# Will this change to a Trainium2 kernel pass its check?

The kernel runs 3 model parts in a row (eva02, sana, gemma270) on the 8 cores of one Trainium2 chip. It is written with Tile and Bass and kept as a source tree under src/, which a build step joins into one file. The check builds it, runs it in the instruction-level simulator with the race detector on, and compares the outputs with a reference. The source before the change passes.

## The change

~~~diff
--- a/src/common/env.py
+++ b/src/common/env.py
@@ -13,10 +13,10 @@
         self.vec_n = Vectors(tc, arena, "vec_n", 3392, [("e_" + n, e(n)) for n in ("g_a", "b_a", "b_q", "b_k", "b_v")])
         self.vec_a = Vectors(tc, arena, "vec_a", 1856, [("e_" + n, e(n)) for n in ("g_m", "b_m", "g_hid", "b_hid")]
                              + [("g_" + n, g(n)) for n in ("g_a", "g_a2", "g_m", "g_m2", "g_qn", "g_kn")] + [("g_" + n, g(n)[0, :]) for n in ("cos", "sin")])
-        self.vec_b = Vectors(tc, arena, "vec_b", 2624, [("s_" + n, s(n)) for n in ("g_a", "b_a", "g_m", "b_m", "b_q", "b_mup")])
+        self.vec_b = Vectors(tc, arena, "vec_b", 2624, [("s_" + n, s(n)) for n in ("g_a", "b_a", "g_m", "b_m", "b_q", "b_mup")], overlap=True)
         self.rows = RowBias(tc, arena, "rows", "rows", 0, 2496, [
-            ("e_b_down", 0, 0, e("b_down")), ("s_b_mdown", 0, 1344, s("b_mdown")), ("e_b_up", 32, 0, e("b_up")), ("s_b_v", 32, 1344, s("b_v")),
-            ("e_b_o", 64, 0, e("b_o")), ("s_b_o", 64, 1344, s("b_o")), ("e_b_gate", 96, 0, e("b_gate")), ("s_b_k", 96, 1344, s("b_k"))])
+            ("e_b_down", 0, 0, e("b_down")), ("s_b_k", 0, 1344, s("b_k")), ("e_b_up", 32, 0, e("b_up")), ("s_b_v", 32, 1344, s("b_v")),
+            ("e_b_o", 64, 0, e("b_o")), ("s_b_o", 64, 1344, s("b_o")), ("e_b_gate", 96, 0, e("b_gate")), ("s_b_mdown", 96, 1344, s("b_mdown"))])
         self.expanded = self.normed = None
         self.sems, self.norms = {}, {n: scratch(arena, n, 4160 + 256 * i) for i, n in enumerate(NORMS)}
     def sem(self, name):
--- a/src/common/vectors.py
+++ b/src/common/vectors.py
@@ -1,7 +1,7 @@
 from src.common.ops import BF16, F32
 class Vectors:
-    def __init__(self, tc, arena, name, at, entries):
-        self.nc, self.arena, self.entries, self.col, n = tc.nc, arena, entries, {}, 0
+    def __init__(self, tc, arena, name, at, entries, overlap=False):
+        self.nc, self.arena, self.entries, self.overlap, self.col, n = tc.nc, arena, entries, overlap, {}, 0
         for key, vec in entries:
             self.col[key] = n
             n += -(-vec.shape[0] // 128)
@@ -18,7 +18,10 @@
             if full:
                 queue.dma_start(out=self.rows[at:at + full, :], in_=vec[0:full * 128].rearrange("(k p) -> k p", p=128)).then_inc(self.landed, 16)
                 self.total += 16
-            if vec.shape[0] % 128:
+            if vec.shape[0] % 128 and self.overlap:
+                queue.dma_start(out=self.rows[at + full:at + full + 1, :], in_=vec[vec.shape[0] - 128:].unsqueeze(0)).then_inc(self.landed, 16)
+                self.total += 16
+            elif vec.shape[0] % 128:
                 queue.dma_start(out=self.rows[at + full:at + full + 1, 0:vec.shape[0] % 128], in_=vec[full * 128:].unsqueeze(0)).then_inc(self.landed, 16)
                 self.total += 16
     def transpose(self, s, ident, ready, bank, lane=None):
--- a/src/eva02/own_norm.py
+++ b/src/eva02/own_norm.py
@@ -25,7 +25,7 @@
     nc.sync.dma_start(out=t["x_own"][:], in_=g("x")[bass.ds(pid // 2 * 128, 128), :]).then_inc(env.sem("x_own"), 16)
     env.vec_a.load(s, nc.sync, True)
     env.rows.load(nc.sync)
-    env.vec_b.load(s, nc.sync, True)
+    env.vec_b.load(s, nc.sync, False)
 def run(env, s, t, g):
     nc, ar, c = env.nc, env.arena, env.consts
     loads(env, s, t, g)
--- a/src/sana/attend.py
+++ b/src/sana/attend.py
@@ -69,5 +69,5 @@
         src = ps[:, :, 0:128].rearrange("p j (h e) -> p j h e", h=4)
         ready.append((s.dve, s.dve.sig(nc.vector.tensor_tensor(out=out, in0=src, in1=rd.unsqueeze(3).to_broadcast([128, 3, 4, 32]), op=MULT))))
     tiles = [(t["mix_s"][:, k * 128:k * 128 + 128], ready[k // 3], None, None, t["mixT"][:, k, :]) for k in range(9)]
-    return Turner(nc, s, ar, env.consts.ident, tiles, [3, 4], bd, lanes=(s.act, s.dve)).all()
+    return Turner(nc, s, ar, env.consts.ident, tiles, [3, 4], bd, lanes=(s.act, s.act, s.dve, s.act, s.dve))
 
--- a/src/sana/config.py
+++ b/src/sana/config.py
@@ -2,9 +2,12 @@
 DEN_EPS = 1e-6
 CHUNK = 384
 TILES = 9
+HIDDEN = 1440
 HIDDEN_TILES = 12
-def width(m):
-    return 128 if m < HIDDEN_TILES - 1 else 32
+def first(m):
+    return min(m * 128, HIDDEN - 128)
+def rows(m):
+    return slice(0, 128) if m < HIDDEN_TILES - 1 else slice(96, 128)
 def cols(n):
     return slice(n * CHUNK, n * CHUNK + CHUNK)
 
--- a/src/sana/layer.py
+++ b/src/sana/layer.py
@@ -2,16 +2,24 @@
 from src.gemma270 import cache, hand
 from src.sana import attend, enter, mlp
 from src.sana.config import CHUNK, cols
+FIRST_STEPS = 4
 def attention(env, s, t):
     q = attend.query(env, s, t)
     attend.open_residual(env, s, t)
     bd = attend.gather_states(env, s, t)
     env.stream.lift("states", s, s.pe, s.pe.n)
-    mx = attend.mix(env, s, t, q, bd)
-    norm = mlp.out_projection(env, s, t, mx)
-    mlp.second_norm(env, s, t, norm)
+    norm = mlp.out_projection(env, s, t, attend.mix(env, s, t, q, bd))
+    turner, loads = mlp.second_norm(env, s, t, norm), []
+    def turn(k):
+        for i in {0: (0, 1), 1: (2,), 2: (3,), 3: (4,)}.get(k, ()):
+            turner.pair(i)
+        return [turner.got[k]]
+    p = mlp.up(env, s, t["h2T_s"], loads, (0, 1, 2), range(FIRST_STEPS), before=turn)
+    env.nc.scalar.preload_act_table_set("gelu_apprx_tanh_and_others")
+    s.hold_all(turner.got[-3:] + [(s.pe, p)], t["h2T_s"], *env.arena.pairs[0:3])
     s.uses(*(t[n] for n in ("xh_s", "hT_s", "every", "qT", "bd", "mix_s", "mixT", "rden", "y")))
     s.uses(env.consts.half, env.vec_b.cols, env.rows.tile)
+    return loads
 def enter_section(env, t, ex, loads):
     with env.lanes.section("s_enter") as s:
         enter.run(env, s, t, loads)
@@ -19,20 +27,31 @@
     env.stream.settle()
 def attention_section(env, t, ex):
     with env.lanes.section("s_attention") as s:
-        attention(env, s, t)
+        loads = attention(env, s, t)
     ex.to_partner("h2_s", t["h2T_s_par"][:], t["h2T_s"][:])
     env.stream.settle()
-def mlp_sections(env, t, ex):
+    return loads
+class KeysBetween:
+    def __init__(self, env, s, t, free):
+        self.args = (env, s, t)
+        self.take(2, free)
+    def take(self, i, free):
+        self.i, self.keys = i, cache.Keys(*self.args, i, [6, 7], free, lanes=(self.args[1].dve,))
+    def __call__(self, k):
+        if not self.keys.left and self.i == 2:
+            self.take(3, self.keys.readers())
+        if self.keys.left:
+            self.keys.group()
+def mlp_sections(env, t, ex, up):
     section, nc = env.lanes.section, env.nc
     with section("s_up") as s:
-        nc.scalar.preload_act_table_set("gelu_apprx_tanh_and_others")
-        up, down, x3 = [], [], mlp.keep_residual(env, s, t)
-        own = mlp.up(env, s, t, 0, t["h2T_s"], up, (0, 1, 2), [], False)
-        keys = x3[1:]
-        for i in (2, 3):
-            keys = cache.turn_keys(env, s, t, i, [6, 7], keys, lanes=(s.dve,))
-        par = mlp.up(env, s, t, 1, t["h2T_s_par"], up, (3, 4, 5), [x3[2]], True)
-        done = mlp.down(env, s, t, 1, down, (6, 7, 0), par, False, [own[3]] + keys)
+        down, x3 = [], mlp.keep_residual(env, s, t)
+        keys = KeysBetween(env, s, t, x3[1:])
+        own = mlp.gelu(env, s, t, 0, (0, 1, 2), mlp.up(env, s, t["h2T_s"], up, (0, 1, 2), range(FIRST_STEPS, 9), after=keys))
+        s.pe.wait(*x3[2])
+        par = mlp.gelu(env, s, t, 1, (3, 4, 5), mlp.up(env, s, t["h2T_s_par"], up, (3, 4, 5), range(9), give=True, after=keys))
+        assert keys.i == 3 and not keys.keys.left
+        done = mlp.down(env, s, t, 1, down, (6, 7, 0), par, [own[3]] + keys.keys.readers())
         for n in range(3):
             lane = (s.dve, s.act, s.dve)[n]
             lane.wait(s.pe, done[n])
@@ -46,17 +65,22 @@
     ex.to_partner("part_s", t["part_s_in"][:], t["part_s"][:])
     env.stream.settle()
     with section("s_down") as s:
-        done = mlp.down(env, s, t, 0, down, (2, 3, 4), None, True, [])
+        x, y = s.dve.sig(nc.vector.tensor_tensor(out=t["x3"][:], in0=t["x3"][:], in1=t["part_s_in"][:], op=ADD)), []
+        s.dve.wait(s.dve, x)
+        def residual(n, p):
+            s.dve.wait(s.pe, p)
+            y.append((s.dve, s.dve.sig(nc.vector.tensor_tensor(out=t["y1"][:, cols(n)], in0=t["x3"][:, cols(n)], in1=env.arena.bank(2 + n)[:, 0:CHUNK], op=ADD))))
+        def after(group, k, done):
+            if group == 0 and k == 11:
+                residual(0, done[0])
+                residual(1, done[1])
+            if group == 1 and k == 6:
+                hand.turn_last_rows(env, s, t, y[0:2], 6, [])
+        done = mlp.down(env, s, t, 0, down, (2, 3, 4), None, [], bias=True, order=((0, 1), (2,)), after=after)
         for n, _ in down:
             env.stream.give(s, n, done[2])
-        x = s.dve.sig(nc.vector.tensor_tensor(out=t["x3"][:], in0=t["x3"][:], in1=t["part_s_in"][:], op=ADD))
-        y = []
-        s.dve.wait(s.dve, x)
-        for n in range(3):
-            s.dve.wait(s.pe, done[n])
-            y.append((s.dve, s.dve.sig(nc.vector.tensor_tensor(out=t["y1"][:, cols(n)], in0=t["x3"][:, cols(n)], in1=env.arena.bank(2 + n)[:, 0:CHUNK], op=ADD))))
+        residual(2, done[2])
         s.hold(*y[2], t["y1"])
-        hand.turn_last_rows(env, s, t, y[0:2], 6, [])
         s.uses(t["x3"], t["part_s_in"], t["hidT_s"], env.rows.tile, env.consts.half, *env.arena.pairs[1:4])
     ex.swap("tokens", t["x_in"][:], t["hand"][:].rearrange("p s k b -> p s (k b)"), block=True)
     env.stream.settle()
--- a/src/sana/loads.py
+++ b/src/sana/loads.py
@@ -8,6 +8,6 @@
         out.append(Load((n, 1440), by_rows(g("w_mup"), k, k + n)))
     out += [three(g("w_mdown"), u) for u in range(3)]
     w = g("w_mdown")
-    out.append(Load((3, 1152), by_rows(w, 9, 11) + [(lambda v: v[0:32, 2], w[1408:1440, :])]))
+    out.append(Load((3, 1152), by_rows(w, 9, 11) + [(lambda v: v[96:128, 2], w[1408:1440, :])]))
     return out
 
--- a/src/sana/mlp.py
+++ b/src/sana/mlp.py
@@ -3,14 +3,21 @@
 from src.common.ops import ADD, FN
 from src.common.turn import Turner
 from src.common.warm import spin
-from src.sana.config import CHUNK, EPS, HIDDEN_TILES, cols, width
-def out_projection(env, s, t, mx):
+from src.sana.config import CHUNK, EPS, HIDDEN_TILES, cols, first, rows
+def out_projection(env, s, t, turner):
     nc, ar = env.nc, env.arena
     norm = RowNorm(env, s, "s_m", EPS)
+    turner.pair(0)
     loads = [env.stream.take(s) for _ in range(3)]
+    pair = lambda k, n: (t["mixT"][:, k, :], loads[k // 3][1][:, k % 3, cols(n)])
+    for k in range(6):
+        if k in (1, 2, 3, 4):
+            turner.pair(k)
+        s.pe.wait(*turner.got[k])
+        for n in range(3):
+            nc.tensor.matmul(ar.bank(5 + n)[:, 0:CHUNK], *pair(k, n), start=False, stop=False)
     for n in range(3):
-        pairs = [(t["mixT"][:, k, :], loads[k // 3][1][:, k % 3, cols(n)]) for k in range(9)]
-        p = s.pe.sig(accumulate(nc, s, ar.bank(5 + n)[:, 0:CHUNK], pairs, True, mx))
+        p = s.pe.sig(accumulate(nc, s, ar.bank(5 + n)[:, 0:CHUNK], [pair(k, n) for k in (6, 7, 8)], True, turner.got[6:9]))
         norm.chunk(ar.bank(5 + n)[:, 0:CHUNK], (s.pe, p))
     for n, _ in loads:
         env.stream.give(s, n, p)
@@ -21,54 +28,59 @@
     nc, ar, xh, v = env.nc, env.arena, t["xh_s"], env.vec_b
     q = [norm.apply(xh[:, cols(n)], ar.bank(5 + n)[:, 0:CHUNK]) for n in range(3)]
     tiles = [(xh[:, k * 128:k * 128 + 128], q[k // 3], v("s_g_m", k), v("s_b_m", k), t["h2T_s"][:, k, :]) for k in range(9)]
-    got = Turner(nc, s, ar, env.consts.ident, tiles, [3, 4, 0, 1, 2], lanes=(s.act, s.dve)).all()
     s.hold(*q[2], ar.pairs[2], ar.pairs[3])
-    for i, bank in enumerate((3, 4, 0, 1, 2)):
-        s.hold(*got[min(2 * i + 1, 8)], ar.pairs[bank // 2], t["h2T_s"])
+    return Turner(nc, s, ar, env.consts.ident, tiles, [3, 4], lanes=(s.act, s.dve))
 def keep_residual(env, s, t):
     out = []
     for n in range(3):
         out.append((s.act, s.act.sig(env.nc.scalar.copy(t["x3"][:, cols(n)], env.arena.bank(5 + n)[:, 0:CHUNK]))))
     s.hold(*out[2], t["x3"])
     return out
-def up(env, s, t, tile, src, loads, banks, free, give):
-    nc, ar, v, got = env.nc, env.arena, env.vec_b, []
-    for w in free:
-        s.pe.wait(*w)
-    for k in range(9):
+def up(env, s, src, loads, banks, ks, give=False, before=None, after=None):
+    nc, ar = env.nc, env.arena
+    for k in ks:
         if k % 2 == 0 and len(loads) < 5:
             loads.append(env.stream.take(s))
+        for w in before(k) if before else ():
+            s.pe.wait(*w)
         w = loads[k // 2][1][:, k % 2]
-        for m in list(range(8)) + ([11, 8, 9, 10] if k == 8 else [8, 9, 10, 11]):
-            p = width(m)
-            ps = ar.bank(banks[m // 4])[0:p, m % 4 * 128:m % 4 * 128 + 128]
-            x = nc.tensor.matmul(ps, w[:, m * 128:m * 128 + p], src[:, k, :], start=k == 0 and m % 4 == 0, stop=k == 8 and m in (3, 7, 10))
+        for m in range(HIDDEN_TILES):
+            ps = ar.bank(banks[m // 4])[:, m % 4 * 128:m % 4 * 128 + 128]
+            x = nc.tensor.matmul(ps, w[:, first(m):first(m) + 128], src[:, k, :], start=k == 0 and m % 4 == 0, stop=k == 8 and m % 4 == 3)
         n = s.pe.sig(x)
         if give and (k % 2 or k == 8):
             env.stream.give(s, loads[k // 2][0], n)
+        if after:
+            after(k)
+    return n
+def gelu(env, s, t, tile, banks, n):
+    nc, ar, v, got = env.nc, env.arena, env.vec_b, []
     s.act.wait(s.pe, n)
     for m in range(HIDDEN_TILES):
-        p = width(m)
-        ps = ar.bank(banks[m // 4])[0:p, m % 4 * 128:m % 4 * 128 + 128]
-        a = s.act.sig(nc.scalar.activation(out=t["hidT_s"][0:p, tile, m, :], in_=ps, func=FN.Gelu_apprx_tanh, bias=v("s_b_mup", m)[0:p], scale=1.0))
+        r = rows(m)
+        ps = ar.bank(banks[m // 4])[r, m % 4 * 128:m % 4 * 128 + 128]
+        a = s.act.sig(nc.scalar.activation(out=t["hidT_s"][r, tile, m, :], in_=ps, func=FN.Gelu_apprx_tanh, bias=v("s_b_mup", m)[r], scale=1.0))
         got.append((s.act, a))
     return got
-def down(env, s, t, tile, loads, banks, hid, bias, free):
+def down(env, s, t, tile, loads, banks, hid, free, bias=False, order=((0, 1, 2),), after=None):
     nc, ar, done = env.nc, env.arena, {}
     for w in free:
         s.pe.wait(*w)
     for n in range(3):
         if bias:
             env.rows.open(env.consts.ones, ar.bank(banks[n])[:, 0:CHUNK], "s_b_mdown", cols(n))
-    for k in range(HIDDEN_TILES):
-        if k % 3 == 0 and len(loads) < 4:
-            loads.append(env.stream.take(s))
-        if hid:
-            s.pe.wait(*hid[k])
-        p = width(k)
-        for n in range(3):
-            x = nc.tensor.matmul(ar.bank(banks[n])[:, 0:CHUNK], t["hidT_s"][0:p, tile, k, :], loads[k // 3][1][0:p, k % 3, cols(n)], start=not bias and k == 0, stop=k == 11)
-            if k == 11:
-                done[n] = s.pe.sig(x)
+    for g, group in enumerate(order):
+        for k in range(HIDDEN_TILES):
+            if k % 3 == 0 and len(loads) < 4:
+                loads.append(env.stream.take(s))
+            if hid:
+                s.pe.wait(*hid[k])
+            r = rows(k)
+            for n in group:
+                x = nc.tensor.matmul(ar.bank(banks[n])[:, 0:CHUNK], t["hidT_s"][r, tile, k, :], loads[k // 3][1][r, k % 3, cols(n)], start=not bias and k == 0, stop=k == 11)
+                if k == 11:
+                    done[n] = s.pe.sig(x)
+            if after:
+                after(g, k, done)
     return done
 
--- a/src/schedule.py
+++ b/src/schedule.py
@@ -22,10 +22,10 @@
     st.fence("stats")
     st.add(sana[5:7])
     st.fence("part")
-    st.add(sana[7:15])
+    st.add(sana[7:14])
+    st.add(gemma_loads.keys(g, 2))
     st.fence("states")
-    st.add(sana[15:17])
-    st.add(gemma_loads.keys(g, 2))
+    st.add(sana[14:17])
     st.add(gemma_loads.keys(g, 3))
     st.add(sana[17:])
     st.add(gemma_loads.weights(g))
@@ -37,9 +37,9 @@
         ex = exchange.Exchange(env.tc, cc)
         sana_layer.enter_section(env, t, ex, eva02_layer.run(env, t, ex))
         y0.send(ex)
-        sana_layer.attention_section(env, t, ex)
+        up = sana_layer.attention_section(env, t, ex)
         y0.store(ex)
-        sana_layer.mlp_sections(env, t, ex)
+        sana_layer.mlp_sections(env, t, ex, up)
         y1.send(ex)
         y1.store(ex)
         gemma_layer.attention_section(env, t, ex)
~~~

## Review

The first question is where the vec_a, vec_b and rows tiles lie and how src/common/env.py sets them up.

~~~text
$ cat -n src/common/env.py | sed -n '1,60p'
1	from src.common.consts import Consts
2	from src.common.lanes import Lanes
3	from src.common.norm import scratch
4	from src.common.rowbias import RowBias
5	from src.common.stream import Stream
6	from src.common.vectors import Vectors
7	NORMS = ("e_a", "e_a2", "e_m", "e_h", "e_p", "s_a", "s_m")
8	class Env:
9	    def __init__(self, tc, arena, ins):
10	        self.tc, self.arena, self.ins, self.nc = tc, arena, ins, tc.nc
11	        self.lanes, self.stream, self.consts = Lanes(tc), Stream(tc, arena), Consts(tc, arena)
12	        e, s, g = (lambda n: ins["eva02_" + n]), (lambda n: ins["sana_" + n]), (lambda n: ins["gemma270_" + n])
13	        self.vec_n = Vectors(tc, arena, "vec_n", 3392, [("e_" + n, e(n)) for n in ("g_a", "b_a", "b_q", "b_k", "b_v")])
14	        self.vec_a = Vectors(tc, arena, "vec_a", 1856, [("e_" + n, e(n)) for n in ("g_m", "b_m", "g_hid", "b_hid")]
15	                             + [("g_" + n, g(n)) for n in ("g_a", "g_a2", "g_m", "g_m2", "g_qn", "g_kn")] + [("g_" + n, g(n)[0, :]) for n in ("cos", "sin")])
16	        self.vec_b = Vectors(tc, arena, "vec_b", 2624, [("s_" + n, s(n)) for n in ("g_a", "b_a", "g_m", "b_m", "b_q", "b_mup")])
17	        self.rows = RowBias(tc, arena, "rows", "rows", 0, 2496, [
18	            ("e_b_down", 0, 0, e("b_down")), ("s_b_mdown", 0, 1344, s("b_mdown")), ("e_b_up", 32, 0, e("b_up")), ("s_b_v", 32, 1344, s("b_v")),
19	            ("e_b_o", 64, 0, e("b_o")), ("s_b_o", 64, 1344, s("b_o")), ("e_b_gate", 96, 0, e("b_gate")), ("s_b_k", 96, 1344, s("b_k"))])
20	        self.expanded = self.normed = None
21	        self.sems, self.norms = {}, {n: scratch(arena, n, 4160 + 256 * i) for i, n in enumerate(NORMS)}
22	    def sem(self, name):
23	        if name not in self.sems:
24	            self.sems[name] = self.tc.alloc_semaphore(name)
25	        return self.sems[name]
~~~

The question here is how src/common/vectors.py loads rows, counts its semaphore and transposes them, and which bytes the new overlapping row load touches.

~~~text
$ cat -n src/common/vectors.py | sed -n '1,80p'
1	from src.common.ops import BF16, F32
2	class Vectors:
3	    def __init__(self, tc, arena, name, at, entries):
4	        self.nc, self.arena, self.entries, self.col, n = tc.nc, arena, entries, {}, 0
5	        for key, vec in entries:
6	            self.col[key] = n
7	            n += -(-vec.shape[0] // 128)
8	        self.n = n
9	        self.rows = arena.place(name + "_rows", [128, 128], BF16, "consts", at + 512)
10	        self.cols = arena.place(name + "_cols", [128, 128], F32, "consts", at)
11	        self.landed, self.total = tc.alloc_semaphore(name), 0
12	    def load(self, s, queue, clear):
13	        if clear:
14	            queue.wait_ge(s.dve.sem, s.dve.sig(self.nc.vector.memset(self.rows[:], 0.0)))
15	        s.uses(self.rows)
16	        for key, vec in self.entries:
17	            at, full = self.col[key], vec.shape[0] // 128
18	            if full:
19	                queue.dma_start(out=self.rows[at:at + full, :], in_=vec[0:full * 128].rearrange("(k p) -> k p", p=128)).then_inc(self.landed, 16)
20	                self.total += 16
21	            if vec.shape[0] % 128:
22	                queue.dma_start(out=self.rows[at + full:at + full + 1, 0:vec.shape[0] % 128], in_=vec[full * 128:].unsqueeze(0)).then_inc(self.landed, 16)
23	                self.total += 16
24	    def transpose(self, s, ident, ready, bank, lane=None):
25	        lane = lane or s.dve
26	        s.pe.wait_dma(self.landed, self.total)
27	        s.pe.wait(s.dve, max(ready, s.dve.n))
28	        ps = self.arena.bank16(bank)[:, 0:self.n]
29	        n = s.pe.sig(self.nc.tensor.transpose(ps, self.rows[0:self.n, :], ident[0:self.n, 0:self.n]))
30	        lane.wait(s.pe, n)
31	        s.uses(self.rows, self.cols)
32	        self.ready = lane.sig(self.nc.scalar.copy(self.cols[:, 0:self.n], ps) if lane is s.act else self.nc.vector.tensor_copy(self.cols[:, 0:self.n], ps))
33	        return self.ready
34	    def __call__(self, key, k=0):
35	        return self.cols[:, self.col[key] + k:self.col[key] + k + 1]
~~~

The lines gave the layout: vec_b has cols at consts offset 2624 and rows at 3136 (2624 plus 512), and clear=True makes the queue wait on a DVE memset of those rows. With the change that wait goes. The weight stream is open: the change moves takes into another section and reorders entries. How does src/common/stream.py place, take, give, fence and lift?

~~~text
$ cat -n src/common/stream.py | sed -n '1,80p'
1	from src.common.arena import BF16, SLOTS, SLOT
2	class Load:
3	    def __init__(self, shape, parts):
4	        self.shape, self.parts = shape, parts
5	class Stream:
6	    def __init__(self, tc, arena):
7	        self.nc, self.arena = tc.nc, arena
8	        self.filled = [tc.alloc_semaphore(f"filled{i}") for i in range(SLOTS)]
9	        self.level = [0] * SLOTS
10	        self.slots = [arena.place(f"slot{i}", [128, SLOT // 2], BF16, "ring", i * SLOT) for i in range(SLOTS)]
11	        self.fences = {}
12	        self.loads, self.issued, self.taken, self.credit, self.target = [], 0, 0, {}, {}
13	    def add(self, loads):
14	        self.loads += loads
15	    def fence(self, name):
16	        self.fences[name] = len(self.loads)
17	    def lift(self, name, s, lane, count):
18	        del self.fences[name]
19	        self.pump(s, after=(lane, count))
20	    def slot(self, n):
21	        return self.slots[n % SLOTS]
22	    def view(self, n):
23	        shape = self.loads[n].shape
24	        size = 1
25	        for d in shape:
26	            size *= d
27	        flat = self.slot(n)[:, 0:size]
28	        if len(shape) == 1:
29	            return flat
30	        names = " ".join("abc"[:len(shape)])
31	        return flat.rearrange(f"p ({names}) -> p {names}", **dict(zip("abc", shape)))
32	    def pump(self, s, upto=None, after=None):
33	        if after:
34	            self.nc.sync.wait_ge(after[0].sem, after[1])
35	        while self.issued < min([upto or len(self.loads), len(self.loads), *self.fences.values()]):
36	            n = self.issued
37	            if n >= SLOTS:
38	                if n - SLOTS not in self.credit:
39	                    return
40	                lane, count = self.credit[n - SLOTS]
41	                if lane is not None:
42	                    self.nc.sync.wait_ge(lane.sem, count)
43	            view = self.view(n)
44	            for pick, src in self.loads[n].parts:
45	                self.nc.sync.dma_start(out=pick(view), in_=src).then_inc(self.filled[n % SLOTS], 16)
46	                self.level[n % SLOTS] += 16
47	            self.target[n] = self.level[n % SLOTS]
48	            s.hold(s.pe, max(s.pe.n, 1), self.slot(n))
49	            self.issued += 1
50	    def peek(self, n):
51	        return self.view(n)
52	    def landed(self, n):
53	        return self.filled[n % SLOTS], self.target[n]
54	    def take(self, s):
55	        n = self.taken
56	        self.taken += 1
57	        s.pe.wait_dma(self.filled[n % SLOTS], self.target[n])
58	        s.late.append((self.slot(n), lambda: n in self.credit))
59	        return n, self.view(n)
60	    def give(self, s, n, count):
61	        self.credit[n] = (s.pe, count)
62	        s.hold(s.pe, count, self.slot(n))
63	        self.pump(s)
64	    def settle(self):
65	        self.credit = {n: (None, 0) for n in self.credit}
66	def by_rows(src, k0, k1, pick=lambda v: v, cols=None, step=1):
67	    src = src[:, :] if cols is None else src[:, cols]
68	    out = []
69	    for k in range(k0, k1, step):
70	        n = min(step, k1 - k)
71	        part = src[k * 128:(k + n) * 128, :].rearrange("(k p) c -> p k c", k=n)
72	        out.append((lambda v, a=k - k0, b=k - k0 + n: pick(v)[:, a:b], part))
73	    return out
~~~

The lane counters are open: sig, wait, hold, hold_all and uses are called in new orders. What does src/common/lanes.py do for each?

~~~text
$ cat -n src/common/lanes.py | sed -n '1,80p'
1	from contextlib import contextmanager
2	class Lane:
3	    def __init__(self, eng, sem):
4	        self.eng, self.sem, self.n, self.seen = eng, sem, 0, {}
5	    def sig(self, inst):
6	        inst.then_inc(self.sem, 1)
7	        self.n += 1
8	        return self.n
9	    def wait(self, other, n):
10	        if n > self.seen.get(id(other), 0):
11	            self.seen[id(other)] = n
12	            self.eng.wait_ge(other.sem, n)
13	    def wait_dma(self, sem, n):
14	        self.eng.wait_ge(sem, n)
15	class Section:
16	    def __init__(self, nc, sems):
17	        self.pe, self.act, self.dve, self.pool = (
18	            Lane(e, s) for e, s in zip((nc.tensor, nc.scalar, nc.vector, nc.gpsimd), sems)
19	        )
20	        self.done, self.all, self.late, self.norm_read = {}, [], [], {}
21	    def hold(self, lane, n, *tensors):
22	        self.done.setdefault((lane.sem, n), []).extend(t[:] for t in tensors)
23	    def hold_all(self, waits, *tensors):
24	        for w in waits:
25	            self.hold(*w, *tensors)
26	    def uses(self, *tensors):
27	        self.all.extend(tensors)
28	    def close(self):
29	        for tensor, given in self.late:
30	            if not given():
31	                self.hold(self.pe, self.pe.n, tensor)
32	        lanes = [x for x in (self.pe, self.act, self.dve, self.pool) if x.n]
33	        for x in lanes:
34	            self.hold(x, x.n, *self.all)
35	        return self.done
36	class Lanes:
37	    def __init__(self, tc):
38	        self.tc = tc
39	        self.sets = [[tc.alloc_semaphore(f"{e}{i}") for e in ("pe", "act", "dve", "pool")] for i in range(2)]
40	        self.turn = 0
41	    @contextmanager
42	    def section(self, name):
43	        s = Section(self.tc.nc, self.sets[self.turn])
44	        self.turn ^= 1
45	        done = {}
46	        with self.tc.tile_critical(name=name, done=done):
47	            yield s
48	            done.update(s.close())
~~~

The Turner is open: the change calls pair and got from outside and gives a five-entry lanes tuple. What does src/common/turn.py do with them?

~~~text
$ cat -n src/common/turn.py | sed -n '1,60p'
1	from src.common.ops import ADD, FN, MULT
2	class Turner:
3	    def __init__(self, nc, s, arena, ident, tiles, banks, free=(), lanes=None):
4	        self.nc, self.s, self.arena, self.ident, self.tiles, self.banks = nc, s, arena, ident, tiles, banks
5	        self.got, self.readers, self.free, self.lanes = [], {}, free, lanes or (s.dve, s.act)
6	    def pair(self, i):
7	        nc, s, bank = self.nc, self.s, self.banks[i % len(self.banks)]
8	        for w in self.readers.get(bank, self.free):
9	            s.pe.wait(*w)
10	        part = self.tiles[2 * i:2 * i + 2]
11	        for j, (src, ready, *_) in enumerate(part):
12	            s.pe.wait(*ready)
13	            p = src.shape[-1]
14	            v = nc.tensor.transpose(self.arena.bank16(bank)[0:p, j * 128:j * 128 + 128], src, self.ident)
15	        n = s.pe.sig(v)
16	        lane = self.lanes[i % len(self.lanes)]
17	        lane.wait(s.pe, n)
18	        for j, (src, ready, g, b, dst) in enumerate(part):
19	            ps = self.arena.bank16(bank)[0:src.shape[-1], j * 128:j * 128 + 128]
20	            if lane is s.act:
21	                v = nc.scalar.activation(out=dst, in_=ps, func=FN.Identity, scale=g, bias=b) if g is not None else nc.scalar.copy(dst, ps)
22	            elif g is not None:
23	                v = nc.vector.tensor_scalar(out=dst, in0=ps, scalar1=g, scalar2=b, op0=MULT, op1=ADD)
24	            else:
25	                v = nc.vector.tensor_copy(dst, ps)
26	            self.got.append((lane, lane.sig(v)))
27	        self.readers[bank] = [self.got[-1]]
28	    def all(self):
29	        for i in range(-(-len(self.tiles) // 2)):
30	            self.pair(i)
31	        return self.got
~~~

The results showed: Stream.take hands out loads strictly in list order, so take order must equal add order; the Turner lane is lanes[i modulo length] and got is appended per tile. What is the order in which src/schedule.py adds loads and fences?

~~~text
$ cat -n src/schedule.py | sed -n '1,60p'
1	from src.common import exchange
2	from src.common.outputs import Gathered
3	from src.eva02 import layer as eva02_layer
4	from src.eva02 import loads as eva02_loads
5	from src.eva02 import plan as eva02_plan
6	from src.gemma270 import layer as gemma_layer
7	from src.gemma270 import loads as gemma_loads
8	from src.gemma270 import plan as gemma_plan
9	from src.sana import layer as sana_layer
10	from src.sana import loads as sana_loads
11	from src.sana import plan as sana_plan
12	def add_loads(env):
13	    e, s, g = (lambda n: env.ins["eva02_" + n]), (lambda n: env.ins["sana_" + n]), (lambda n: env.ins["gemma270_" + n])
14	    eva, sana, st = eva02_loads.loads(e), sana_loads.loads(s), env.stream
15	    st.add(eva[:1])
16	    st.fence("start")
17	    st.add(eva[1:10])
18	    st.add(gemma_loads.keys(g, 0))
19	    st.add(eva[10:])
20	    st.add(gemma_loads.keys(g, 1))
21	    st.add(sana[:5])
22	    st.fence("stats")
23	    st.add(sana[5:7])
24	    st.fence("part")
25	    st.add(sana[7:15])
26	    st.fence("states")
27	    st.add(sana[15:17])
28	    st.add(gemma_loads.keys(g, 2))
29	    st.add(gemma_loads.keys(g, 3))
30	    st.add(sana[17:])
31	    st.add(gemma_loads.weights(g))
32	def run(env, outs):
33	    add_loads(env)
34	    t = env.arena.place_all(eva02_plan.PLAN | sana_plan.PLAN | gemma_plan.plan())
35	    y0, y1 = (Gathered(env, f"y{i}", t[n], w, outs[i]) for i, (n, w) in enumerate((("y", 1024), ("y1", 1152))))
36	    with exchange.opened(env.tc, t, [y0.rows, y1.rows]) as cc:
37	        ex = exchange.Exchange(env.tc, cc)
38	        sana_layer.enter_section(env, t, ex, eva02_layer.run(env, t, ex))
39	        y0.send(ex)
40	        sana_layer.attention_section(env, t, ex)
41	        y0.store(ex)
42	        sana_layer.mlp_sections(env, t, ex)
43	        y1.send(ex)
44	        y1.store(ex)
45	        gemma_layer.attention_section(env, t, ex)
46	        gemma_layer.mlp_sections(env, t, ex, outs[2])
~~~

The take order of key weights is open from the results above, because Keys is now constructed and stepped between matmul steps. What does src/gemma270/cache.py take, give and wait for, and does it already hold a Keys class?

~~~text
$ cat -n src/gemma270/cache.py | sed -n '1,80p'
1	from src.gemma270.loads import KEY_TILES
2	def load_values(env, s, t, lane, n):
3	    nc = env.nc
4	    nc.sync.wait_ge(lane.sem, n)
5	    for b in range(2):
6	        src = env.ins["gemma270_v_past"][b, 0].rearrange("(p t) e -> p t e", p=128)
7	        for a in range(0, 17, 6):
8	            tiles = slice(a, min(a + 6, 17))
9	            nc.sync.dma_start(out=t["V"][:, b, tiles], in_=src[:, tiles]).then_inc(env.sem("values"), 16)
10	    s.uses(t["V"])
11	class Keys:
12	    def __init__(self, env, s, t, i, banks, free=(), lanes=None):
13	        self.env, self.s, self.t, self.banks, self.free, self.lanes = env, s, t, banks, free, lanes or (s.act,)
14	        self.b, self.t0, t1 = KEY_TILES[i]
15	        self.load, self.w = env.stream.take(s)
16	        self.left = [(j, a, min(a + 4, t1)) for j in range(2) for a in range(self.t0, t1, 4)]
17	        self.read, self.n = {}, 0
18	        s.uses(t["KT"])
19	    def group(self):
20	        nc, ar, s = self.env.nc, self.env.arena, self.s
21	        (j, a, z), bank, lane = self.left.pop(0), self.banks[self.n % len(self.banks)], self.lanes[self.n % len(self.lanes)]
22	        for x in self.read.get(bank, self.free):
23	            s.pe.wait(*x)
24	        for k in range(a, z):
25	            v = nc.tensor.transpose(ar.bank16(bank)[:, (k - a) * 128:(k - a) * 128 + 128], self.w[:, k - self.t0, j * 128:j * 128 + 128], self.env.consts.ident)
26	        p = s.pe.sig(v)
27	        lane.wait(s.pe, p)
28	        dst, src = self.t["KT"][:, self.b, j, a * 128:z * 128], ar.bank16(bank)[:, 0:(z - a) * 128]
29	        self.read[bank] = [(lane, lane.sig(nc.scalar.copy(dst, src) if lane is s.act else nc.vector.tensor_copy(dst, src)))]
30	        self.n += 1
31	        if not self.left:
32	            self.env.stream.give(s, self.load, p)
33	    def readers(self):
34	        return [x for r in self.read.values() for x in r]
35	def turn_keys(env, s, t, i, banks, free=(), lanes=None):
36	    keys = Keys(env, s, t, i, banks, free, lanes)
37	    while keys.left:
38	        keys.group()
39	    return keys.readers()
~~~

The index of each sana load in the stream list is open from the results above. How many entries does src/sana/loads.py make, and of which weights?

~~~text
$ cat -n src/sana/loads.py | sed -n '1,20p'
1	from src.common.stream import Load, by_rows
2	def three(w, u):
3	    return Load((3, 1152), by_rows(w, 3 * u, 3 * u + 3))
4	def loads(g):
5	    out = [three(g(n), u) for n in ("w_k", "w_v", "w_q", "w_o") for u in range(3)]
6	    for k in range(0, 9, 2):
7	        n = min(2, 9 - k)
8	        out.append(Load((n, 1440), by_rows(g("w_mup"), k, k + n)))
9	    out += [three(g("w_mdown"), u) for u in range(3)]
10	    w = g("w_mdown")
11	    out.append(Load((3, 1152), by_rows(w, 9, 11) + [(lambda v: v[0:32, 2], w[1408:1440, :])]))
12	    return out
~~~

Those lines showed stream order (two mup loads, keys 2, three mup loads, keys 3, mdown), a Keys class, and groups taken in order. The query, gather and mix steps and their banks are open. What does src/sana/attend.py do with banks 5 to 7 and with the loads?

~~~text
$ cat -n src/sana/attend.py | sed -n '1,75p'
1	from src.common.linear import accumulate
2	from src.common.ops import ADD, FN, MAX, MULT
3	from src.common.turn import Turner
4	from src.common.warm import spin
5	from src.sana.config import CHUNK, DEN_EPS, TILES, cols
6	def query(env, s, t):
7	    nc, ar, v = env.nc, env.arena, env.vec_b
8	    loads = [env.stream.take(s) for _ in range(3)]
9	    got = []
10	    for m in range(9):
11	        ps = ar.bank(m // 4)[:, m % 4 * 128:m % 4 * 128 + 128]
12	        w = accumulate(nc, s, ps, [(loads[k // 3][1][:, k % 3, m * 128:m * 128 + 128], t["hT_s"][:, k, :]) for k in range(TILES)])
13	        if m % 4 < 3 and m < 8:
14	            continue
15	        p = s.pe.sig(w)
16	        lane = (s.act, s.dve)[m // 4 % 2]
17	        lane.wait(s.pe, p)
18	        for i in range(m // 4 * 4, m + 1):
19	            src = ar.bank(m // 4)[:, i % 4 * 128:i % 4 * 128 + 128]
20	            if lane is s.act:
21	                x = nc.scalar.activation(out=t["qT"][:, i, :], in_=src, func=FN.Relu, bias=v("s_b_q", i), scale=1.0)
22	            else:
23	                x = nc.vector.tensor_scalar(out=t["qT"][:, i, :], in0=src, scalar1=v("s_b_q", i), scalar2=0.0, op0=ADD, op1=MAX)
24	            got.append((lane, lane.sig(x)))
25	    for n, _ in loads:
26	        env.stream.give(s, n, p)
27	    return got
28	def open_residual(env, s, t):
29	    nc, ar, c = env.nc, env.arena, env.consts
30	    env.rows.wait(s)
31	    for n in range(3):
32	        env.rows.open(c.ones, ar.bank(5 + n)[:, 0:CHUNK], "s_b_o", cols(n))
33	        nc.tensor.matmul(ar.bank(5 + n)[:, 0:CHUNK], c.ident, t["y"][:, cols(n)], start=False, stop=False)
34	    spin(nc, s, ar, 4, c.ident, t["hT_s"][:].rearrange("p a b -> p (a b)")[:, 0:512], 3, [])
35	def gather_states(env, s, t):
36	    nc, ar, bd = env.nc, env.arena, t["bd"]
37	    ps = ar.bank(3)[:, 0:297].rearrange("p (j f) -> p j f", f=33)
38	    p = s.pe.sig(accumulate(nc, s, ar.bank(3)[:, 0:297], [(env.consts.ident, t["every"][:, r, :]) for r in range(8)]))
39	    got = []
40	    for q in range(4):
41	        lane = (s.dve, s.act)[q // 2]
42	        lane.wait(s.pe, p)
43	        r = slice(q * 32, q * 32 + 32)
44	        for dst, src in ((bd[r, :, q * 32:q * 32 + 32], ps[r, :, 0:32]), (bd[r, :, 128 + q:129 + q], ps[r, :, 32:33])):
45	            n = lane.sig(nc.vector.tensor_copy(dst, src) if lane is s.dve else nc.scalar.copy(dst, src))
46	        got.append((lane, n))
47	    spin(nc, s, ar, 4, env.consts.ident, t["hT_s"][:].rearrange("p a b -> p (a b)")[:, 0:512], 5, [])
48	    return got
49	def mix(env, s, t, q, bd):
50	    nc, ar = env.nc, env.arena
51	    for w in bd:
52	        s.pe.wait(*w)
53	    ready = []
54	    for b in range(3):
55	        ps = ar.bank(b)[:, 0:396].rearrange("p (j f) -> p j f", f=132)
56	        for w in (q[3], q[7], q[8])[b:b + 1]:
57	            s.pe.wait(*w)
58	        for j in range(3):
59	            s.pe.wait(*q[3 * b + j])
60	            v = nc.tensor.matmul(ps[:, j], t["qT"][:, 3 * b + j, :], t["bd"][:, 3 * b + j, :], start=True, stop=True)
61	        p = s.pe.sig(v)
62	        s.dve.wait(s.pe, p)
63	        rd = t["rden"][:, b].rearrange("p (j h) -> p j h", h=4)
64	        n = s.dve.sig(nc.vector.tensor_scalar(out=rd, in0=ps[:, :, 128:132], scalar1=DEN_EPS, scalar2=None, op0=ADD))
65	        s.dve.wait(s.dve, n)
66	        n = s.dve.sig(nc.vector.reciprocal(out=rd, in_=rd))
67	        s.dve.wait(s.dve, n)
68	        out = t["mix_s"][:, cols(b)].rearrange("p (j h e) -> p j h e", j=3, h=4)
69	        src = ps[:, :, 0:128].rearrange("p j (h e) -> p j h e", h=4)
70	        ready.append((s.dve, s.dve.sig(nc.vector.tensor_tensor(out=out, in0=src, in1=rd.unsqueeze(3).to_broadcast([128, 3, 4, 32]), op=MULT))))
71	    tiles = [(t["mix_s"][:, k * 128:k * 128 + 128], ready[k // 3], None, None, t["mixT"][:, k, :]) for k in range(9)]
72	    return Turner(nc, s, ar, env.consts.ident, tiles, [3, 4], bd, lanes=(s.act, s.dve)).all()
~~~

Hazards now open: y1 bytes once down is split, h2T_s bytes, key group counts, section boundaries. Where does each sana tile lie?

~~~text
$ cat -n src/sana/plan.py | sed -n '1,60p'
1	from src.common.ops import BF16, F32
2	PLAN = {
3	    "xh_s": ([128, 1152], BF16, "work", 0),
4	    "state": ([128, 297], BF16, "work", 2304),
5	    "rden": ([128, 3, 12], F32, "work", 2912),
6	    "hT_s": ([128, 9, 128], BF16, "work", 4096),
7	    "kk": ([128, 1152], BF16, "work", 6400),
8	    "vv": ([128, 36, 33], BF16, "work", 8704),
9	    "mix_s": ([128, 1152], BF16, "work", 11104),
10	    "mixT": ([128, 9, 128], BF16, "work", 13408),
11	    "bd": ([128, 9, 132], BF16, "work", 15712),
12	    "qT": ([128, 9, 128], BF16, "work", 22144),
13	    "x3": ([128, 1152], F32, "work", 26752),
14	    "hidT_s": ([128, 2, 12, 128], BF16, "work", 31360),
15	    "h2T_s": ([128, 9, 128], BF16, "work", 37888),
16	    "part_s": ([128, 1152], BF16, "work", 11104),
17	    "y1": ([128, 1152], BF16, "work", 22144),
18	    "every": ([128, 8, 297], BF16, "land", 6336),
19	    "h2T_s_par": ([128, 9, 128], BF16, "land", 11104),
20	    "part_s_in": ([128, 1152], BF16, "land", 13408),
21	}
~~~

y1 ends at 24448, below hidT_s at 31360. The early turn of the last rows is open. What does src/gemma270/hand.py read, write and wait for?

~~~text
$ cat -n src/gemma270/hand.py | sed -n '1,50p'
1	from src.common.ops import ADD, MULT
2	from src.gemma270.config import MASK
3	def turn_last_rows(env, s, t, ready, bank, free):
4	    nc, ar = env.nc, env.arena
5	    for w in ready + free:
6	        s.pe.wait(*w)
7	    for k in range(5):
8	        v = nc.tensor.transpose(ar.bank16(bank)[:, k * 128:k * 128 + 128], t["y1"][:, k * 128:k * 128 + 128], env.consts.ident)
9	    s.dve.wait(s.pe, s.pe.sig(v))
10	    src = ar.bank16(bank)[:, 0:640].rearrange("p (k t) -> p k t", k=5)[:, :, 112:128].rearrange("p k (s b) -> p s k b", b=2)
11	    s.hold(s.dve, s.dve.sig(nc.vector.tensor_copy(t["hand"][:], src)), t["hand"])
12	def prepare(env, s, t):
13	    nc, v, c = env.nc, env.vec_a, env.consts
14	    one = v.cols[:, v.col["g_g_a"]:v.col["g_g_a"] + 20]
15	    n = s.pool.sig(nc.gpsimd.tensor_scalar(out=one, in0=one, scalar1=1.0, scalar2=None, op0=ADD))
16	    mul = lambda out, a, b, k=1.0: s.pool.sig(nc.gpsimd.tensor_scalar(out=out, in0=a, scalar1=b, scalar2=k, op0=MULT, op1=MULT))
17	    s.pool.wait(s.pool, n)
18	    for key, heads in (("g_g_qn", slice(0, 4)), ("g_g_kn", slice(4, 5))):
19	        n_h = heads.stop - heads.start
20	        at = v.col[key]
21	        lo_hi = v.cols[:, at:at + 2].unsqueeze(1).to_broadcast([128, n_h, 2])
22	        mul(t["turn_c"][:, 0, heads, :], lo_hi, v("g_cos"))
23	        mul(t["turn_c"][:, 1, heads, 0:1], v.cols[:, at + 1:at + 2].unsqueeze(1).to_broadcast([128, n_h, 1]), v("g_sin"), -1.0)
24	        mul(t["turn_c"][:, 1, heads, 1:2], v.cols[:, at:at + 1].unsqueeze(1).to_broadcast([128, n_h, 1]), v("g_sin"))
25	    for b in range(2):
26	        col = c.ident[:, b:b + 1].to_broadcast([128, 4])
27	        s.pool.sig(nc.gpsimd.tensor_scalar(out=t["mask"][:, 4 * b:4 * b + 4], in0=col, scalar1=MASK, scalar2=-MASK, op0=MULT, op1=ADD))
28	    n = s.pool.sig(nc.gpsimd.memset(t["k_new"][:], 0.0))
29	    s.uses(v.cols, t["turn_c"], t["mask"], t["k_new"])
30	    return n
~~~

Open from the results above: the size of each key load, and direct users of stream positions. Which lines define KEY_TILES, and use peek, landed, lift or fence?

~~~text
$ grep -rnE 'KEY_TILES|def (accumulate|spin|keys)|\.(peek|landed|lift|fence|pump)\(|"(hand|y1|KT|x_in)": ' src
src/sana/layer.py:9:    env.stream.lift("states", s, s.pe, s.pe.n)
src/sana/plan.py:17:    "y1": ([128, 1152], BF16, "work", 22144),
src/sana/enter.py:29:def keys_values(env, s, t, turner):
src/sana/enter.py:78:    env.stream.lift("part", s, s.dve, x2)
src/schedule.py:16:    st.fence("start")
src/schedule.py:22:    st.fence("stats")
src/schedule.py:24:    st.fence("part")
src/schedule.py:26:    st.fence("states")
src/common/warm.py:1:def spin(nc, s, arena, bank, lhsT, rhs, n, ready):
src/common/stream.py:19:        self.pump(s, after=(lane, count))
src/common/stream.py:63:        self.pump(s)
src/common/linear.py:1:def accumulate(nc, s, out, pairs, opened=False, ready=(), before=None):
src/gemma270/plan.py:15:    out = {"KT": ([128, 2, 2, 2176], BF16, "cache", 17408), "V": ([128, 2, 17, 256], BF16, "cache", 0),
src/gemma270/plan.py:16:           "x_in": ([128, 8, 10], BF16, "land", 15712), "x2_all": ([128, 8, 10], F32, "land", 15872), "parts": ([128, 8, 80], BF16, "land", 16192)}
src/gemma270/cache.py:1:from src.gemma270.loads import KEY_TILES
src/gemma270/cache.py:14:        self.b, self.t0, t1 = KEY_TILES[i]
src/gemma270/loads.py:2:KEY_TILES = ((0, 0, 9), (0, 9, 17), (1, 0, 9), (1, 9, 17))
src/gemma270/loads.py:3:def keys(g, i):
src/gemma270/loads.py:4:    b, t0, t1 = KEY_TILES[i]
src/eva02/attention.py:19:    env.stream.lift("start", s, s.pe, pr.last)
src/eva02/hidden.py:51:                env.stream.lift("stats", s, s.pe, s.pe.n)
src/eva02/own_norm.py:15:    env.stream.pump(s, 1)
src/eva02/own_norm.py:74:    nc, ar, v, w = env.nc, env.arena, env.vec_n, env.stream.peek(0)
src/eva02/own_norm.py:77:    s.pe.wait_dma(*env.stream.landed(0))
src/eva02/own_norm.py:89:    nc, v, w = env.nc, env.vec_n, env.stream.peek(0)
src/eva02/own_norm.py:90:    s.dve.wait_dma(*env.stream.landed(0))
~~~

KEY_TILES give 6 groups for load 2 (2 x 3) and 4 for load 3 (2 x 2), so the second key load is taken on the seventh after-call, past the five of the own half. Not opened: exchange internals. What result does the check give for the changed kernel?

## Verdict

1. The change splits up() over s_attention and s_up, interleaves key turns and up(), moves s_b_mdown to partition 96 and drops the vec_b memset.
2. vec_b: its last row held 32 values over zeros. Now vec[1312:1440] fills it; transpose (vectors.py 24-29) waits for all DMAs and reads rows 0 to n. rows(11) picks 96:128, hidden 1408 to 1439, which matches the w_mdown rows.
3. Stream: takes must follow list order. They run mup, mup, keys 2, three mup, keys 3, mdown. KEY_TILES give 6 and 4 groups; five calls fall in the own half, so keys 3 is taken on the seventh, after the k=8 take. Fourteen calls cover ten groups.
4. Banks: mix's DVE reads of banks 0 to 2 precede the mixT turns that PE waits for; banks 3 and 4 are covered by got[6:9]. The section edge is ordered by hold_all plus late slots (stream.py 58, lanes.py 28-31). Bank 5 waits for x3[2]; keys use x3[1:]; down waits for own[3] and the key readers.
5. s_down: y1 (22144-24448) shares nothing with x3 or hidT_s (26752-37504). Residuals wait for done[n]; y[2] follows the DVE copy that waits for the PE reads of y1.
6. The greatest risk is take order, and it comes out right. Exchange internals stay unread, weighed as a small open risk.

Forecast: passes.

## The check

~~~text
tile_stack_eva02_sana_gemma270.py: 47 modules, 1885 lines
Relative error of output 0 in the simulator: 4.780e-03
Relative error of output 1 in the simulator: 4.270e-03
Relative error of output 2 in the simulator: 5.732e-03
1 passed
~~~

## What the pass rests on

The check passed, with errors of 4.780e-03, 4.270e-03 and 5.732e-03. The reader list that keys 3 gets from keys 2 guards banks 6 and 7 between steps. Open: does the race detector judge by semaphore order or by simulated time?

~~~text
$ grep -rnE '[Rr]ace detector|vector clock|happens.before' docs
(library or docs, not printed)
~~~

Line 206 of docs/trainium-docs/memories/02-psum.md, as printed by that search, says unordered accesses of two engines to one bank and quadrant are reported whatever their bytes, so order decides. Does the kernel still pass when keys 3 no longer waits for the readers of keys 2?

KeysBetween hands the DVE readers of keys 2 to keys 3 as its free list, so the PE waits for them before it overwrites banks 6 and 7. Keys 2 turns its fifth group into bank 6 and its sixth into bank 7. With an empty list, the first transpose of keys 3 into bank 6 has no wait for the DVE copy of the fifth group: the sixth group waited for the fourth group's copy. The race detector should report PE writing a bank that DVE reads in s_up, a data race.

~~~diff
--- a/src/sana/layer.py
+++ b/src/sana/layer.py
@@ -39,7 +39,7 @@
         self.i, self.keys = i, cache.Keys(*self.args, i, [6, 7], free, lanes=(self.args[1].dve,))
     def __call__(self, k):
         if not self.keys.left and self.i == 2:
-            self.take(3, self.keys.readers())
+            self.take(3, [])
         if self.keys.left:
             self.keys.group()
 def mlp_sections(env, t, ex, up):
~~~

Data race: the race detector should stop the run in s_up with a PSUM conflict between a PE transpose of keys 3 into bank 6 or 7 and the DVE copy of keys 2 from it.

~~~text
tile_stack_eva02_sana_gemma270.py: 47 modules, 1885 lines
E   concourse.bass_interp.WorkerRaceCondition: Worker process crashed during simulation: 4 (exit code 1), 5 (exit code 1), 7 (exit code 1), 8 (exit code 1)
E   Worker 4 raised bass_rust.PsumBankConflict: PSUM bank conflict (core 3): PE WRITE(pair3) and the earlier DVE READ(pair3) both use PSUM bank 6, partitions 0-31, and nothing orders them: the earlier instruction is DVE instruction #172 and engine PE is only synchronized with DVE instructions through #171. Two engines may not access one 2048-byte PSUM bank within the same 32-partition quadrant at the same time, reads included and whether or not their bytes overlap (here partitions 0-127 on DVE and 0-127 on PE): the bank is one single-ported RAM per partition and the hardware does not arbitrate. On trn2 the NEFF runs to completion and NRT reports TRAINIUM_NC_ERROR_TYPE_PSUM_COLLISION (NRT_EXEC_COMPLETED_WITH_ERR, code 1004), a colliding read can return corrupted data and a colliding Activation or DVE write is mostly dropped; measured for every pairing of a PE write, an Activation read or write and a DVE read or write in one block, clean across quadrants and across banks. Order the two with a semaphore wait, or put them on different banks. (neuron-cc's scheduler fences such pairs, in a
E   Prior Instruction I-7168 : DVE TensorCopy wait:S[pe1]>=113 out=[dt.bfloat16@timed_kernel/KT_201_set+7040:[[8704, 128], [1, 512]]] in=[dt.bfloat16@pair3_set:[[2048, 128], [1, 512]]]  update:S[dve1]++1 layer=timed_kernel
E   Current Instruction I-7215 :  PE Matmult wait:S[filled6]>=128 out=[dt.bfloat16@pair3_set:[[2048, 128], [1, 128]]] in=[dt.bfloat16@timed_kernel/tables_b_109_set:[[384, 128], [1, 128]], dt.bfloat16@timed_kernel/slot6_100_set:[[3584, 128], [1, 128]]] start_tensor_calc=True stop_tensor_calc=True is_transpose=True tile_size=(128, 128) tile_position=(0, 0)  layer=timed_kernel
E   Prior READ AP: PhysicalAccessPattern(ap=[[2048, 128], [1, 512]], offset=0, dtype=dt.bfloat16, dynamic_ap_info=None, memref='pair3', memsetref='pair3_set', shape_register=None, bass_ap=None)
E   Current WRITE AP: PhysicalAccessPattern(ap=[[2048, 128], [1, 128]], offset=0, dtype=dt.bfloat16, dynamic_ap_info=None, memref='pair3', memsetref='pair3_set', shape_register=None, bass_ap=None)
E   Prior Instruction Traceback:
E     File "test_sim_stack_eva02_sana_gemma270.py", line 1161, in test_tile_stack_eva02_sana_gemma270
E       _rtest()
E     File "test_sim_stack_eva02_sana_gemma270.py", line 867, in test_tile_stack_eva02_sana_gemma270
E       _ret = tile_stack_eva02_sana_gemma270_kernel(tc, ins, outs)
E     File "src/main.py:17, in tile_stack_eva02_sana_gemma270_kernel
E       schedule__run(common_env__Env(tc, common_arena__Arena(tc.nc, ctx), ins), outs)
E     File "src/schedule.py:42, in schedule__run
E       sana_layer__mlp_sections(env, t, ex, up)
E     File "src/sana/layer.py:50, in sana_layer__mlp_sections
E       own = sana_mlp__gelu(env, s, t, 0, (0, 1, 2), sana_mlp__up(env, s, t["h2T_s"], up, (0, 1, 2), range(sana_layer__FIRST_STEPS, 9), after=keys))
E     File "src/sana/mlp.py:54, in sana_mlp__up
E       after(k)
E     File "src/sana/layer.py:44, in __call__
E       self.keys.group()
E     File "src/gemma270/cache.py:29, in group
E       self.read[bank] = [(lane, lane.sig(nc.scalar.copy(dst, src) if lane is s.act else nc.vector.tensor_copy(dst, src)))]
E   Current Instruction Traceback:
E     File "test_sim_stack_eva02_sana_gemma270.py", line 1161, in test_tile_stack_eva02_sana_gemma270
E       _rtest()
E     File "test_sim_stack_eva02_sana_gemma270.py", line 867, in test_tile_stack_eva02_sana_gemma270
E       _ret = tile_stack_eva02_sana_gemma270_kernel(tc, ins, outs)
E     File "src/main.py:17, in tile_stack_eva02_sana_gemma270_kernel
E       schedule__run(common_env__Env(tc, common_arena__Arena(tc.nc, ctx), ins), outs)
E     File "src/schedule.py:42, in schedule__run
E       sana_layer__mlp_sections(env, t, ex, up)
E     File "src/sana/layer.py:52, in sana_layer__mlp_sections
E       par = sana_mlp__gelu(env, s, t, 1, (3, 4, 5), sana_mlp__up(env, s, t["h2T_s_par"], up, (3, 4, 5), range(9), give=True, after=keys))
E     File "src/sana/mlp.py:54, in sana_mlp__up
E       after(k)
E     File "src/sana/layer.py:44, in __call__
E       self.keys.group()
E     File "src/gemma270/cache.py:25, in group
E       v = nc.tensor.transpose(ar.bank16(bank)[:, (k - a) * 128:(k - a) * 128 + 128], self.w[:, k - self.t0, j * 128:j * 128 + 128], self.env.consts.ident)
E   (The other workers' errors are in this exception's `raised`, and on stderr.)
1 failed
~~~

## Why

In src/sana/layer.py, KeysBetween hands keys.readers() of key load 2 to key load 3 as its free list, so in Keys.group (src/gemma270/cache.py) PE waits for the DVE copies into KT before it transposes into banks 6 and 7 again. With that list emptied, the run ended in PsumBankConflict on bank 6: PE was synchronized with DVE through #171, while the copy was #172. The runs do not isolate the other parts of the change, such as the stream order in src/schedule.py, the overlapping vec_b row or the split down loop. In the source before the change and in the version that passed, key load 3 received the readers of key load 2; with an empty list in the changed kernel, the check failed.

Read before the verdict: src/common/env.py:1-60, src/common/vectors.py:1-80, src/common/stream.py:1-80, src/common/lanes.py:1-80, src/common/turn.py:1-60, src/schedule.py:1-60, src/gemma270/cache.py:1-80, src/sana/loads.py:1-20, src/sana/attend.py:1-75, src/sana/plan.py:1-60, src/gemma270/hand.py:1-50.
